# Will this change to a Trainium2 kernel pass its check?

The kernel runs 3 model parts in a row (gptneo, yuan, nllbd) on the 8 cores of one Trainium2 chip. It is written with Tile and Bass and kept as a source tree under src/, which a build step joins into one file. The check builds it, runs it in the instruction-level simulator with the race detector on, and compares the outputs with a reference. The source before the change passes.

## The change

~~~diff
--- a/src/common/arena.py
+++ b/src/common/arena.py
@@ -51,7 +51,7 @@
     "n_out": (R1 + 10 * KB, (512,), BF),
     "n_got": (R1 + 11 * KB, (8, 140), BF),
     "n_mixes": (R1 + 14 * KB, (8, 128), BF),
-    "n_p": (R1 + 16 * KB, (2, 384), F32),
+    "n_p": (R1 + 16 * KB, (2, 384), BF),
     "n_pb": (R1 + 19 * KB, (2, 384), BF),
     "n_pT": (R1 + 21 * KB, (2, 3, 128), BF),
     "n_part": (R1 + 23 * KB, (8, 128), BF),
@@ -112,7 +112,7 @@
     "n_payp": (1, (128,), BF),
     "n_qp": (1, (128,), BF),
     "n_kp": (5, (128,), BF),
-    "n_htp": (1, (4, 128), BF),
+    **{f"n_htp{c}": ((1, 5)[c], (2, 128), BF) for c in range(2)},
     **{f"n_sc{h}": (2 + h, (384,), F32) for h in range(2)},
     **{f"n_dn{h}": (2 + h, (512,), F32) for h in range(2)},
     **{f"n_pt{h}": (4 + h, (3, 128), BF) for h in range(2)},
--- a/src/nllbd/ffn.py
+++ b/src/nllbd/ffn.py
@@ -4,18 +4,22 @@
 def run(core):
     nc, mem, sem = core.nc, core.mem, core.sem
     pe, act, dve, pool = nc.tensor, nc.scalar, nc.vector, nc.gpsimd
+    for c in range(2):
+        pe.wait_ge(sem["n_post"], 8 + 2 * c)
+        for m in range(2):
+            block = mem["n_out"][:, 256 * c + 128 * m : 256 * c + 128 * m + 128]
+            x = pe.transpose(mem[f"n_htp{c}"][:, m, :], block, mem["ident"])
+        x.then_inc(sem["n_ht"], 1)
+        dve.wait_ge(sem["n_ht"], c + 1)
+        dve.tensor_scalar(mem["n_hidT"][:, 2 * c : 2 * c + 2, :], mem[f"n_htp{c}"], 0.0, None, ALU.max).then_inc(sem["n_hid"], 1)
+    pe.wait_ge(sem["n_w_down"], 16)
     for m in range(4):
-        pe.wait_ge(sem["n_post"], 8 if m < 2 else 10)
-        x = pe.transpose(mem["n_htp"][:, m, :], mem["n_out"][:, 128 * m : 128 * m + 128], mem["ident"])
-    x.then_inc(sem["n_ht"], 1)
-    dve.wait_ge(sem["n_ht"], 1)
-    dve.tensor_scalar(mem["n_hidT"], mem["n_htp"], 0.0, None, ALU.max).then_inc(sem["n_hid"], 1)
-    pe.wait_ge(sem["n_w_down"], 16)
-    pe.wait_ge(sem["n_hid"], 1)
-    for n in range(2):
-        for m in range(4):
+        if m % 2 == 0:
+            pe.wait_ge(sem["n_hid"], m // 2 + 1)
+        for n in range(2):
             x = pe.matmul(mem[f"n_dn{n}"], mem["n_hidT"][:, m, :], mem["n_w_down"][:, m, 512 * n : 512 * n + 512], start=m == 0, stop=m == 3)
-        x.then_inc(sem["n_dn"], 1)
+            if m == 3:
+                x.then_inc(sem["n_dn"], 1)
     part = mem["n_part"].rearrange("p s f -> p (s f)")
     act.wait_ge(sem["n_dn"], 1)
     act.copy(part[:, 0:512], mem["n_dn0"]).then_inc(sem["n_dna"], 1)
--- a/src/nllbd/plan.py
+++ b/src/nllbd/plan.py
@@ -4,7 +4,7 @@
 SEMS += ["n_ht", "n_hid", "n_dn", "n_dna", "n_dnv", "n_y2", "n_y2e", "n_w_o", "n_w_up", "n_w_co", "n_w_down"]
 SITES = ("a", "c", "m")
 SLOTS = [f"n_pay_{s}" for s in SITES] + ["n_mix_a", "n_mix_c", "n_parts", "n_y2_all"]
-MEM, W_CK, W_CV, W_QKV, W_CQ = 25, 26, 27, 31, 35
+MEM, W_CK, W_CV, W_QKV, W_CQ = 25, 26, 27, 32, 35
 WIDTH = {"a": 384, "c": 128, "m": 512}
 COL = {"a": 0, "c": 384, "m": 512}
 BIAS = {"a": "nllbd_b_q", "c": "nllbd_b_cq", "m": "nllbd_b_up"}
@@ -16,10 +16,10 @@
 def projections(core):
     w = core.mem["n_w_qkv"]
     loads = [(w[:, :, 128 * i : 128 * i + 128], rows(core, n), []) for i, n in enumerate("qkv")]
-    return loads, [(core.mem["n_w_cq"], rows(core, "cq"), [("y_mixes", ARRIVED)])]
+    return loads + [(core.mem["n_w_cq"], rows(core, "cq"), [("y_mixes", ARRIVED)])]
 def late_loads(core, site):
     act, mem, sem = core.nc.scalar, core.mem, core.sem
     act.wait_ge(sem[f"n_pay_{site}"], ARRIVED)
-    for n in {"a": ("o", "down"), "c": ("co", "up")}[site]:
+    for n in {"a": ("o", "up"), "c": ("co", "down")}[site]:
         act.dma_start(mem["n_w_" + n], rows(core, n)).then_inc(sem["n_w_" + n], 16)
 
--- a/src/schedule.py
+++ b/src/schedule.py
@@ -51,9 +51,7 @@
     values.run(core, 1, range(4))
     values.close(core, 1)
     values.send(core)
-    prepare.row(core, 0, 0)
-    prepare.row(core, 0, 1)
-    warm.run(core, 4, "warm", core.mem["y_v1"][:, 0, :])
+    warm.run(core, 18, "warm", core.mem["y_v1"][:, 0, :])
     output.run(core, 0)
     norms.send(core, 0, core.mem["y1_own"][:, 0:128], core.mem["y1_own"][:, 0:128])
     output.run(core, 1)
@@ -61,7 +59,8 @@
     mem = core.mem
     w = mem["n_w_qkv"].rearrange("p r n -> p (r n)")[:, 0:512]
     nllbd.late_loads(core, "a")
-    warm.run(core, 8, "n_rowp", w)
+    prepare.row(core, 0, 0)
+    prepare.row(core, 0, 1)
     norms.project(core, 0)
     attend.queries(core, 0)
     attend.run(core, 0)
@@ -72,17 +71,17 @@
     norms.send(core, 1, mem["n_x"], mem["n_x_bf"])
     residual.keep(core, 0)
     nllbd.late_loads(core, "c")
-    warm.run(core, 10, "warm", w)
+    prepare.row(core, 2, 0)
+    warm.run(core, 2, "warm", w)
     norms.project(core, 1)
     attend.queries(core, 1)
     attend.run(core, 1)
-    prepare.row(core, 2, 0)
-    warm.run(core, 4, "warm", w)
+    prepare.row(core, 2, 1)
+    warm.run(core, 2, "warm", w)
     residual.add(core, 1)
     norms.send(core, 2, mem["n_x"], mem["n_x_bf"])
     residual.keep(core, 1)
-    prepare.row(core, 2, 1)
-    warm.run(core, 6, "warm", w)
+    warm.run(core, 14, "warm", w)
     norms.project(core, 2)
     output.spread(core)
     ffn.run(core)
--- a/src/yuan/plan.py
+++ b/src/yuan/plan.py
@@ -3,7 +3,6 @@
 SEMS += ["y_qx", "y_soft", "y_exp", "y_dg", "y_pv", "y_pn", "y_mx", "y_mix", "y_out", "y_y1", "y_res"]
 SLOTS = ["y_mixes", "y_y1_all"]
 K0, W_QKV, K1, V0, W_O, SOURCES, V1 = 8, 12, 15, 19, 23, 25, 28
-NEXT = 31
 BANKS = 32
 def cache(core, which, chunk):
     src = core.ins[f"yuan_{which}_past"][:, :, :, :].rearrange("(n l) h (s j) e -> (l h s) n (j e)", l=2, j=4)
@@ -20,5 +19,5 @@
     for c in range(2):
         cols = ins["yuan_w_o"][:, bass.ds(pid * 128 + 1024 * c, 128)].rearrange("(k p) n -> p k n", p=128)
         w_o.append((mem["y_w_o"][:, :, c, :], cols, [("y_proj", 2)]))
-    return k[:4] + w + k[4:] + v[:4] + w_o + sources + v[4:7] + projections[0] + v[7:] + projections[1]
+    return k[:4] + w + k[4:] + v[:4] + w_o + sources + v[4:] + projections
 
--- a/src/yuan/values.py
+++ b/src/yuan/values.py
@@ -9,7 +9,7 @@
         pe.wait_ge(sem["y_soft"], 8 * s + 8)
         pe.wait_ge(sem["y_qkv"], 2)
     for c in chunks:
-        i = (V0, V1)[s] + c + (3 if 4 * s + c == 7 else 0)
+        i = (V0, V1)[s] + c
         pe.wait_ge(sem[RING_NAMES[i % RING]], 16 * (i // RING + 1))
         for g in range(8 * c, 8 * c + 8):
             for j in range(4):
~~~

## Review

The diff changes the type of n_p, splits n_htp over banks 1 and 5, renumbers ring loads and moves prepare.row calls. The start is src/common/arena.py, the first hunk's file: where do n_p and the weight tiles lie?

~~~text
$ cat -n src/common/arena.py | sed -n '1,80p'
1	from src.common.types import BF, F32
2	KB = 1024
3	R1, R2, R3, R4, R5, R6, R7, R8 = (k * KB for k in (0, 32, 64, 88, 120, 152, 160, 162))
4	TOP = 204 * KB
5	REGIONS = {
6	    "g_w_up": (R1, (16, 1024), BF),
7	    "g_w_down": (R2, (8, 2048), BF),
8	    "y_k0": (R4, (32, 512), BF),
9	    "y_w_qkv": (R3, (16, 3, 256), BF),
10	    "y_k1": (R1, (32, 512), BF),
11	    "y_v0": (R2, (32, 512), BF),
12	    "y_v1": (R5, (32, 512), BF),
13	    "y_w_o": (R3, (16, 2, 128), BF),
14	    "n_w_qkv": (R3 + 8 * KB, (8, 384), BF),
15	    **{f"n_w_{n}": (R3 + k * KB, (8, 128), BF) for n, k in (("o", 14), ("ck", 16), ("cv", 18), ("cq", 20), ("co", 22))},
16	    "n_w_up": (R4, (8, 512), BF),
17	    "n_w_down": (R4 + 8 * KB, (4, 1024), BF),
18	    "n_memT": (R4 + 22 * KB, (8, 3, 128), BF),
19	    "y_qx": (R6, (32, 128), BF),
20	    "y_px": (R7, (2, 32, 4, 4), BF),
21	}
22	GPTNEO = {
23	    "g_x": (R8, (2048,), BF),
24	    "g_xn": (R8 + 4 * KB, (2048,), BF),
25	    "g_hT": (R8 + 8 * KB, (16, 128), BF),
26	    "g_hidT": (R8 + 12 * KB, (8, 128), BF),
27	    "g_part": (R8 + 14 * KB, (8, 256), BF),
28	    "g_got": (R8 + 18 * KB, (8, 256), BF),
29	}
30	YUAN = {
31	    "y_y0T": (R8, (16, 128), BF),
32	    "y_t1": (R8 + 4 * KB, (4, 2, 64), F32),
33	    "y_t2": (R8 + 6 * KB, (4, 2, 64), F32),
34	    "y_qkv": (R8 + 8 * KB, (6, 128), BF),
35	    "y_qm": (R8 + 9 * KB + 512, (2, 128), BF),
36	    "y_km": (R8 + 10 * KB, (2, 128), BF),
37	    "y_vT": (R8 + 10 * KB + 512, (2, 128), BF),
38	    "y_diag": (R8 + 11 * KB, (128,), BF),
39	    "y_pv": (R8 + 14 * KB, (2, 128), F32),
40	    "y_s": (R8 + 12 * KB, (132,), F32),
41	    "y_p": (R8 + 12 * KB + 544, (132,), F32),
42	    "y_pb": (R8 + 13 * KB + 128, (128,), BF),
43	    "y_pt": (R8 + 13 * KB + 384, (4, 32), BF),
44	    "y_sq": (R8 + 14 * KB, (2048,), BF),
45	    "y_mix": (R8 + 18 * KB, (8, 2, 128), BF),
46	}
47	NLLBD = {
48	    "n_mem": (R8, (3, 1024), BF),
49	    "n_rows": (R1, (2, 1024), F32),
50	    "n_z": (R1 + 8 * KB, (512,), F32),
51	    "n_out": (R1 + 10 * KB, (512,), BF),
52	    "n_got": (R1 + 11 * KB, (8, 140), BF),
53	    "n_mixes": (R1 + 14 * KB, (8, 128), BF),
54	    "n_p": (R1 + 16 * KB, (2, 384), F32),
55	    "n_pb": (R1 + 19 * KB, (2, 384), BF),
56	    "n_pT": (R1 + 21 * KB, (2, 3, 128), BF),
57	    "n_part": (R1 + 23 * KB, (8, 128), BF),
58	    "n_parts": (R1 + 25 * KB, (8, 128), BF),
59	    "y2": (R1 + 27 * KB, (8, 128), BF),
60	    "n_hidT": (R1 + 29 * KB, (4, 128), BF),
61	    "n_x": (R1 + 30 * KB, (128,), F32),
62	    "n_x_bf": (R1 + 30 * KB + 512, (128,), BF),
63	    "n_x_lo": (R1 + 30 * KB + 768, (128,), BF),
64	    "n_y2_own": (R1 + 31 * KB, (128,), BF),
65	    "n_qT": (R1 + 31 * KB + 256, (128,), BF),
66	    "n_kT": (R1 + 31 * KB + 512, (128,), BF),
67	    "n_mix_own": (R1 + 31 * KB + 768, (128,), BF),
68	    "n_pay": (R4 + 28 * KB, (140,), BF),
69	    "n_ckT": (R4 + 29 * KB, (384,), BF),
70	    "n_cv": (R4 + 30 * KB, (3, 128), BF),
71	}
72	KEPT = {
73	    "y0": (R8 + 22 * KB, (8, 256), BF),
74	    "y1": (R8 + 26 * KB, (8, 256), BF),
75	    "brow": (R8 + 30 * KB, (3072,), BF),
76	    "y0_own": (R8 + 36 * KB, (256,), BF),
77	    "y_mix_own": (R8 + 36 * KB + 512, (2, 128), BF),
78	    "y1_own": (R8 + 37 * KB, (256,), BF),
79	    "y0_res": (R8 + 37 * KB + 512, (2, 128), BF),
80	    "x_own": (R8 + 38 * KB, (256,), BF),
~~~

The lines place n_p at R1 plus 16 KB, the attention weights from R3 plus 8 KB, and n_w_up and n_w_down over y_k0 at R4. They show no PSUM banks. Further down the same file: who shares banks 1 and 5 with the two halves of n_htp, and where does n_rowp lie?

~~~text
$ cat -n src/common/arena.py | sed -n '81,150p'
81	    "vrow": (R8 + 38 * KB + 512, (128,), BF),
82	    "mask": (R8 + 38 * KB + 768, (128,), BF),
83	    "ident": (R8 + 39 * KB, (128,), BF),
84	    "ones": (R8 + 39 * KB + 256, (128,), BF),
85	    "cs": (R8 + 39 * KB + 512, (2, 64), BF),
86	    "vec": (R8 + 40 * KB, (96,), F32),
87	    "vec_bf": (R8 + 40 * KB + 384, (96,), BF),
88	    "small": (R8 + 40 * KB + 576, (40,), F32),
89	    "half": (R8 + 40 * KB + 736, (1,), F32),
90	    "gown": (R8 + 40 * KB + 768, (3,), F32),
91	}
92	SBUF = REGIONS | GPTNEO | YUAN | NLLBD | KEPT
93	PSUM = {
94	    "vec_p": (7, (96,), BF),
95	    "cs_p": (7, (128,), F32),
96	    **{f"t{i}": (i, (4, 128), BF) for i in range(4)},
97	    **{f"g_dn{i}": (i, (2, 256), F32) for i in range(4)},
98	    **{f"g_up{i}": (4 + i, (4, 128), F32) for i in range(2)},
99	    "g_y0": (6, (256,), F32),
100	    **{f"y_kt{i}": ((4, 5, 7)[i], (2, 512), BF) for i in range(3)},
101	    "y_qk": (6, (4, 2, 64), F32),
102	    "y_v": (0, (256,), F32),
103	    "y_tp": (1, (6, 128), BF),
104	    "y_sn": (1, (2, 128), F32),
105	    "y_pn": (1, (128,), F32),
106	    **{f"y_sc{i}": (2 + i, (4, 4, 32), F32) for i in range(2)},
107	    **{f"y_mx{i}": ((0, 6)[i], (128,), F32) for i in range(2)},
108	    **{f"y_y1{c}": (2 + c, (128,), F32) for c in range(2)},
109	    "n_u0": (0, (256,), F32),
110	    "n_u1": (4, (256,), F32),
111	    "n_mx": (0, (128,), F32),
112	    "n_payp": (1, (128,), BF),
113	    "n_qp": (1, (128,), BF),
114	    "n_kp": (5, (128,), BF),
115	    "n_htp": (1, (4, 128), BF),
116	    **{f"n_sc{h}": (2 + h, (384,), F32) for h in range(2)},
117	    **{f"n_dn{h}": (2 + h, (512,), F32) for h in range(2)},
118	    **{f"n_pt{h}": (4 + h, (3, 128), BF) for h in range(2)},
119	    "n_rowp": (6, (512,), F32),
120	    **{f"n_memp{c}": ((4, 5, 7)[c], (8, 128), BF) for c in range(3)},
121	    "n_memk": (3, (384,), F32),
122	    "n_memv": (7, (3, 128), F32),
123	    "n_y": (7, (128,), F32),
124	    "warm": (5, (512,), F32),
125	}
~~~

The diff moves prepare.row and warm.run in src/schedule.py. Which stages stand around those moved lines, and in what order?

~~~text
$ cat -n src/schedule.py | sed -n '1,80p'
1	from src.common import consts, exchange, stream, vectors, warm
2	from src.gptneo import down, norm, reduce, up
3	from src.gptneo import plan as gptneo
4	from src.nllbd import attend, ffn, prepare, residual, sources
5	from src.nllbd import norm as norms
6	from src.nllbd import plan as nllbd
7	from src.yuan import keys, output, project, rotary, scores, softmax, values
8	from src.yuan import plan as yuan
9	SEMS = consts.NAMES + stream.RING_NAMES + vectors.NAMES + gptneo.SEMS + yuan.SEMS + nllbd.SEMS
10	SLOTS = exchange.SLOTS + gptneo.SLOTS + yuan.SLOTS + nllbd.SLOTS
11	def run(core):
12	    gptneo.load_input(core)
13	    vectors.load(core)
14	    loads = gptneo.stream(core)
15	    stream.issue(core, loads, 0)
16	    stream.issue(core, loads + yuan.stream(core, core.nc.sync.partition_id(), nllbd.sources(core), nllbd.projections(core)), len(loads))
17	    consts.build(core)
18	    pid = core.nc.gpsimd.partition_id()
19	    norm.run(core)
20	    gptneo.own_input(core, pid)
21	    vectors.own_gains(core, pid)
22	    consts.build_late(core)
23	    up.run(core)
24	    vectors.spread_turns(core)
25	    down.run(core)
26	    reduce.send_parts(core)
27	    keys.transpose(core, range(0, 8))
28	    reduce.run(core)
29	    output.residual(core, pid)
30	    keys.transpose(core, range(8, 16))
31	    project.run(core)
32	    rotary.turn(core)
33	    rotary.flip(core)
34	    rotary.expand(core, 0)
35	    scores.new(core)
36	    for n in range(16, 32):
37	        scores.cached(core, 0, [2 * n - 32, 2 * n - 31])
38	        keys.transpose(core, [n])
39	    rotary.expand(core, 1)
40	    softmax.run(core, 0)
41	    scores.cached(core, 1, range(16))
42	    softmax.new_value(core, 0)
43	    sources.flip(core)
44	    scores.cached(core, 1, range(16, 32))
45	    values.run(core, 0, range(4))
46	    softmax.run(core, 1)
47	    sources.keys(core)
48	    sources.values(core)
49	    values.close(core, 0)
50	    softmax.new_value(core, 1)
51	    values.run(core, 1, range(4))
52	    values.close(core, 1)
53	    values.send(core)
54	    prepare.row(core, 0, 0)
55	    prepare.row(core, 0, 1)
56	    warm.run(core, 4, "warm", core.mem["y_v1"][:, 0, :])
57	    output.run(core, 0)
58	    norms.send(core, 0, core.mem["y1_own"][:, 0:128], core.mem["y1_own"][:, 0:128])
59	    output.run(core, 1)
60	def decode(core):
61	    mem = core.mem
62	    w = mem["n_w_qkv"].rearrange("p r n -> p (r n)")[:, 0:512]
63	    nllbd.late_loads(core, "a")
64	    warm.run(core, 8, "n_rowp", w)
65	    norms.project(core, 0)
66	    attend.queries(core, 0)
67	    attend.run(core, 0)
68	    prepare.row(core, 1, 0)
69	    prepare.row(core, 1, 1)
70	    warm.run(core, 4, "warm", w)
71	    residual.add(core, 0)
72	    norms.send(core, 1, mem["n_x"], mem["n_x_bf"])
73	    residual.keep(core, 0)
74	    nllbd.late_loads(core, "c")
75	    warm.run(core, 10, "warm", w)
76	    norms.project(core, 1)
77	    attend.queries(core, 1)
78	    attend.run(core, 1)
79	    prepare.row(core, 2, 0)
80	    warm.run(core, 4, "warm", w)
~~~

The PSUM map puts n_htp0 in bank 1 beside n_payp and n_qp, n_htp1 in bank 5 beside n_kp, n_pt1 and warm, and n_rowp alone with y_mx1, y_qk and g_y0 in bank 6. The schedule calls prepare.row; what does it wait for, read and overwrite?

~~~text
$ cat -n src/nllbd/prepare.py | sed -n '1,40p'
1	from src.common.stream import RING, RING_NAMES
2	from src.common.vectors import ROWS, WIDTHS, first
3	from src.nllbd.plan import BIAS, COL, SITES, W_CQ, W_QKV, WIDTH
4	VECTORS = [(f"nllbd_g_{s}", f"nllbd_b_{s}") for s in SITES]
5	def row(core, i, j):
6	    pe, act, mem, sem = core.nc.tensor, core.nc.scalar, core.mem, core.sem
7	    site = SITES[i]
8	    w, ps, cols = mem[("n_w_qkv", "n_w_cq", "n_w_up")[i]], mem["n_rowp"][:, : WIDTH[site]], slice(COL[site], COL[site] + WIDTH[site])
9	    for load in (range(W_QKV, W_QKV + 3), [W_CQ], [])[i]:
10	        pe.wait_ge(sem[RING_NAMES[load % RING]], 16 * (load // RING + 1))
11	    if i == 2:
12	        pe.wait_ge(sem["n_w_up"], 16)
13	    pe.wait_ge(sem["y_mix"], 2)
14	    pe.wait_ge(sem["n_rowe"], 2 * i + j)
15	    pe.wait_ge(sem["n_meme"], 5)
16	    at = first(ROWS, VECTORS[i][j])
17	    for r in range(8):
18	        vec = mem["vec_bf"][:, at + r : at + r + 1].to_broadcast([128, 128])
19	        x = pe.matmul(ps, vec, w[:, r, :], start=r == 0, stop=r == 7 and j == 0)
20	    if j == 1:
21	        b = first(WIDTHS, BIAS[site])
22	        x = pe.matmul(ps, mem["ones"][0:1, :], mem["brow"][0:1, b : b + WIDTH[site]], start=False, stop=True)
23	    x.then_inc(sem["n_rows"], 1)
24	    act.wait_ge(sem["n_rows"], 2 * i + j + 1)
25	    act.copy(mem["n_rows"][:, j, cols], ps).then_inc(sem["n_rowe"], 1)
~~~

prepare.row waits for ring counts of W_QKV and W_CQ, n_w_up, y_mix 2, n_rowe 2i+j and n_meme 5, and writes bank 6 on the tensor engine. The diff renumbers ring loads and drops NEXT: who uses NEXT, RING, the W_ constants, and the semaphores n_rowe, n_rows, n_meme and y_mix?

~~~text
$ grep -rnE '\bNEXT\b|BANKS|\bRING\b|W_QKV|W_CQ|W_CK|W_CV|\bMEM\b|n_rowe|n_rows|n_meme|"y_mix"|ARRIVED =' src
src/gptneo/down.py:1:from src.common.stream import RING, RING_NAMES
src/gptneo/down.py:11:        pe.wait_ge(sem[RING_NAMES[(DOWN + c) % RING]], 16 * ((DOWN + c) // RING + 1))
src/gptneo/up.py:1:from src.common.stream import RING, RING_NAMES
src/gptneo/up.py:15:        pe.wait_ge(sem[RING_NAMES[(UP + c) % RING]], 16 * ((UP + c) // RING + 1))
src/nllbd/norm.py:29:    w, rows = mem[("n_w_qkv", "n_w_cq", "n_w_up")[i]], mem["n_rows"][:, :, COL[site] : COL[site] + WIDTH[site]]
src/nllbd/norm.py:37:    dve.wait_ge(sem["n_rowe"], 2 * i + 2)
src/nllbd/sources.py:1:from src.common.stream import RING, RING_NAMES
src/nllbd/sources.py:3:from src.nllbd.plan import MEM, W_CK, W_CV
src/nllbd/sources.py:6:    pe.wait_ge(sem[RING_NAMES[MEM % RING]], 16 * (MEM // RING + 1))
src/nllbd/sources.py:15:        act.copy(mem["n_memT"][:, :, c, :], mem[f"n_memp{c}"]).then_inc(sem["n_meme"], 1)
src/nllbd/sources.py:18:    pe.wait_ge(sem[RING_NAMES[W_CK % RING]], 16 * (W_CK // RING + 1))
src/nllbd/sources.py:19:    pe.wait_ge(sem["n_meme"], 3)
src/nllbd/sources.py:26:    act.copy(mem["n_ckT"], mem["n_memk"]).then_inc(sem["n_meme"], 1)
src/nllbd/sources.py:29:    pe.wait_ge(sem[RING_NAMES[W_CV % RING]], 16 * (W_CV // RING + 1))
src/nllbd/sources.py:30:    pe.wait_ge(sem["n_meme"], 4)
src/nllbd/sources.py:38:    act.copy(mem["n_cv"], mem["n_memv"]).then_inc(sem["n_meme"], 1)
src/nllbd/plan.py:2:SEMS = ["n_rows", "n_rowe", "n_mem", "n_meme", "n_pay", "n_payt", "n_paye", "n_payc", "n_stat", "n_u", "n_post"]
src/nllbd/plan.py:7:MEM, W_CK, W_CV, W_QKV, W_CQ = 25, 26, 27, 31, 35
src/nllbd/prepare.py:1:from src.common.stream import RING, RING_NAMES
src/nllbd/prepare.py:3:from src.nllbd.plan import BIAS, COL, SITES, W_CQ, W_QKV, WIDTH
src/nllbd/prepare.py:9:    for load in (range(W_QKV, W_QKV + 3), [W_CQ], [])[i]:
src/nllbd/prepare.py:10:        pe.wait_ge(sem[RING_NAMES[load % RING]], 16 * (load // RING + 1))
src/nllbd/prepare.py:13:    pe.wait_ge(sem["y_mix"], 2)
src/nllbd/prepare.py:14:    pe.wait_ge(sem["n_rowe"], 2 * i + j)
src/nllbd/prepare.py:15:    pe.wait_ge(sem["n_meme"], 5)
src/nllbd/prepare.py:23:    x.then_inc(sem["n_rows"], 1)
src/nllbd/prepare.py:24:    act.wait_ge(sem["n_rows"], 2 * i + j + 1)
src/nllbd/prepare.py:25:    act.copy(mem["n_rows"][:, j, cols], ps).then_inc(sem["n_rowe"], 1)
src/nllbd/attend.py:27:        pe.wait_ge(sem["n_meme"], 5)
src/common/arena.py:45:    "y_mix": (R8 + 18 * KB, (8, 2, 128), BF),
src/common/arena.py:49:    "n_rows": (R1, (2, 1024), F32),
src/common/stream.py:1:RING = 8
src/common/stream.py:2:RING_NAMES = [f"ring{i}" for i in range(RING)]
src/common/stream.py:6:        if i >= RING:
src/common/stream.py:7:            sync.wait_ge(core.sem[RING_NAMES[i % RING]], 16 * (i // RING))
src/common/stream.py:10:        sync.dma_start(dst, src).then_inc(core.sem[RING_NAMES[i % RING]], 16)
src/common/exchange.py:2:ARRIVED = 16
src/common/exchange.py:3:LANDING = ["g_got", "y0", "y_mix", "y1", "n_got", "n_mixes", "n_parts", "y2"]
src/yuan/output.py:3:from src.common.stream import RING, RING_NAMES
src/yuan/output.py:14:    acc, mix, w = mem[f"y_y1{c}"], mem["y_mix"], mem["y_w_o"][:, :, c, :]
(59 lines in all)
~~~

src/common/stream.py:6-7 waits for the previous load on a ring before each issue with i >= RING. norm.py:37 waits n_rowe at 2i+2. What do the attention writers of n_p require of its type, and who touches banks 1 and 5?

~~~text
$ cat -n src/nllbd/attend.py | sed -n '1,80p'
1	from src.common.types import ACT, ALU, FREE
2	from src.common.exchange import gather
3	BLOCKS = (1, 3)
4	FLIPPED = (2, 1)
5	def queries(core, i):
6	    nc, mem, sem = core.nc, core.mem, core.sem
7	    pe, act, dve = nc.tensor, nc.scalar, nc.vector
8	    if i == 0:
9	        pe.wait_ge(sem["mask"], 2)
10	        for h in range(2):
11	            pe.matmul(mem[f"n_sc{h}"][:, :128], mem["ident"], mem["mask"], start=True, stop=False)
12	    pe.wait_ge(sem["n_post"], (2, 6)[i])
13	    for b, bank in ((0, "n_qp"), (1, "n_kp"))[: FLIPPED[i]]:
14	        pe.transpose(mem[bank], mem["n_out"][:, 128 * b : 128 * b + 128], mem["ident"]).then_inc(sem["n_flip"], 1)
15	    act.wait_ge(sem["n_flip"], 2 * i + 1)
16	    act.activation(mem["n_qT"], mem["n_qp"], ACT.Copy, scale=0.125).then_inc(sem["n_flipe"], 1)
17	    if i == 0:
18	        dve.wait_ge(sem["n_flip"], 2)
19	        dve.tensor_copy(mem["n_kT"], mem["n_kp"]).then_inc(sem["n_flipe"], 1)
20	def run(core, i):
21	    nc, mem, sem = core.nc, core.mem, core.sem
22	    pe, act, dve, pool = nc.tensor, nc.scalar, nc.vector, nc.gpsimd
23	    n, kT, small = 128 * BLOCKS[i], mem[("n_kT", "n_ckT")[i]], mem["small"]
24	    value = (lambda c: mem["n_out"][:, 256:384]) if i == 0 else (lambda c: mem["n_cv"][:, c, :])
25	    pe.wait_ge(sem["n_flipe"], (2, 3)[i])
26	    if i == 1:
27	        pe.wait_ge(sem["n_meme"], 5)
28	    for h in range(2):
29	        hs = slice(64 * h, 64 * h + 64)
30	        pe.matmul(mem[f"n_sc{h}"][:, :n], mem["n_qT"][hs, :], kT[hs, :], start=i == 1, stop=True).then_inc(sem["n_sc"], 1)
31	    for h in range(2):
32	        dve.wait_ge(sem["n_sc"], 2 * i + h + 1)
33	        dve.reduce_max(small[:, 32 + h : 33 + h], mem[f"n_sc{h}"][:, :n], FREE, negate=True).then_inc(sem["n_max"], 1)
34	    for h in range(2):
35	        act.wait_ge(sem["n_max"], 2 * i + h + 1)
36	        act.activation(mem["n_p"][:, h, :n], mem[f"n_sc{h}"][:, :n], ACT.Exp, bias=small[:, 32 + h : 33 + h], accum_out=small[:, 34 + h : 35 + h]).then_inc(sem["n_exp"], 1)
37	    for h in range(2):
38	        dve.wait_ge(sem["n_exp"], 2 * i + h + 1)
39	        dve.reciprocal(small[:, 36 + h : 37 + h], small[:, 34 + h : 35 + h]).then_inc(sem["n_prob"], 1)
40	        dve.wait_ge(sem["n_prob"], 4 * i + 2 * h + 1)
41	        dve.tensor_scalar(mem["n_pb"][:, h, :n], mem["n_p"][:, h, :n], small[:, 36 + h : 37 + h], None, ALU.mult).then_inc(sem["n_prob"], 1)
42	        pe.wait_ge(sem["n_prob"], 4 * i + 2 * h + 2)
43	        for c in range(BLOCKS[i]):
44	            x = pe.transpose(mem[f"n_pt{h}"][:, c, :], mem["n_pb"][:, h, 128 * c : 128 * c + 128], mem["ident"])
45	        x.then_inc(sem["n_pt"], 1)
46	    act.wait_ge(sem["n_pt"], 2 * i + 1)
47	    act.copy(mem["n_pT"][:, 0, : BLOCKS[i], :], mem["n_pt0"][:, : BLOCKS[i], :]).then_inc(sem["n_pte"], 1)
48	    dve.wait_ge(sem["n_pt"], 2 * i + 2)
49	    dve.tensor_copy(mem["n_pT"][:, 1, : BLOCKS[i], :], mem["n_pt1"][:, : BLOCKS[i], :]).then_inc(sem["n_ptv"], 1)
50	    pe.wait_ge(sem["n_post"], (4, 6)[i])
51	    for h in range(2):
52	        hs = slice(64 * h, 64 * h + 64)
53	        pe.wait_ge(sem[("n_pte", "n_ptv")[h]], i + 1)
54	        for c in range(BLOCKS[i]):
55	            x = pe.matmul(mem["n_mx"][hs, :], value(c)[:, hs], mem["n_pT"][:, h, c, :], start=c == 0, stop=c == BLOCKS[i] - 1)
56	    x.then_inc(sem["n_mix"], 1)
57	    act.wait_ge(sem["n_mix"], i + 1)
58	    if i == 1:
59	        act.wait_ge(sem["sent"], 96)
60	    act.copy(mem["n_mix_own"], mem["n_mx"]).then_inc(sem["n_mixe"], 1)
61	    pool.wait_ge(sem["n_mixe"], i + 1)
62	    gather(core, mem["n_mixes"], mem["n_mix_own"], ("n_mix_a", "n_mix_c")[i], "sent", "R p f -> S p R f")
~~~

In attend.py n_p is written at line 36 and read at line 41 with the sum in small, and PE waits n_ptv at line 53 after n_pt1 of bank 5 is read. norm.py is named by the grep at lines 29 and 37: how do its n_post increments match the waits 8 and 10, and what orders bank 1 once the rows come later?

~~~text
$ cat -n src/nllbd/norm.py | sed -n '1,75p'
1	from src.common.exchange import ARRIVED, gather
2	from src.common.types import ACT, ALU, F32
3	from src.nllbd.plan import COL, SITES, WIDTH
4	BEFORE = (3, 5, 7)
5	def send(core, i, x, x_bf):
6	    nc, mem, sem = core.nc, core.mem, core.sem
7	    pe, act, dve, pool = nc.tensor, nc.scalar, nc.vector, nc.gpsimd
8	    pay = mem["n_pay"]
9	    for eng in (pe, dve):
10	        eng.wait_ge(*((sem["y_y1"], 1) if i == 0 else (sem["n_xc"], 2 * i - (eng is pe))))
11	    for eng in (act, dve):
12	        eng.wait_ge(sem["sent"], 16 * BEFORE[i])
13	    pe.transpose(mem["n_payp"], x_bf, mem["ident"]).then_inc(sem["n_payt"], 1)
14	    act.wait_ge(sem["gown"], 1)
15	    act.wait_ge(sem["n_payt"], i + 1)
16	    act.activation(pay[:, 0:128], mem["n_payp"], ACT.Copy, scale=mem["gown"][:, i : i + 1]).then_inc(sem["n_paye"], 1)
17	    dve.bn_stats(pay.bitcast(F32)[:, 64:70], x).then_inc(sem["n_pay"], 1)
18	    pool.wait_ge(sem["n_paye"], i + 1)
19	    pool.wait_ge(sem["n_pay"], i + 1)
20	    gather(core, mem["n_got"].bitcast(F32), pay.bitcast(F32), f"n_pay_{SITES[i]}", "sent", "R p f -> S p R f")
21	PIECES = (((0, 256), (256, 384)), ((0, 128),), ((0, 256), (256, 512)))
22	POSTS = (0, 4, 6, 10)
23	US = (0, 2, 3)
24	def project(core, i):
25	    nc, mem, sem = core.nc, core.mem, core.sem
26	    pe, dve, pool = nc.tensor, nc.vector, nc.gpsimd
27	    site = SITES[i]
28	    got, small, u, z = mem["n_got"], mem["small"], (mem["n_u0"], mem["n_u1"]), mem["n_z"]
29	    w, rows = mem[("n_w_qkv", "n_w_cq", "n_w_up")[i]], mem["n_rows"][:, :, COL[site] : COL[site] + WIDTH[site]]
30	    dve.wait_ge(sem[f"n_pay_{site}"], ARRIVED)
31	    dve.bn_aggr(small[:, 16:18], got.bitcast(F32)[:, :, 64:70]).then_inc(sem["n_stat"], 1)
32	    dve.wait_ge(sem["n_stat"], 3 * i + 1)
33	    dve.tensor_scalar(small[:, 18:19], small[:, 17:18], 1e-5, None, ALU.add).then_inc(sem["n_stat"], 1)
34	    pool.wait_ge(sem["n_stat"], 3 * i + 2)
35	    pool.tensor_tensor(small[:, 19:20], small[:, 18:19], mem["half"], ALU.pow).then_inc(sem["n_stat"], 1)
36	    pe.wait_ge(sem[f"n_pay_{site}"], ARRIVED)
37	    dve.wait_ge(sem["n_rowe"], 2 * i + 2)
38	    for j, (a, b) in enumerate(PIECES[i]):
39	        at = POSTS[i] + 2 * j
40	        for r in range(8):
41	            x = pe.matmul(u[j][:, : b - a], got[:, r, 0:128], w[:, r, a:b], start=r == 0, stop=r == 7)
42	        x.then_inc(sem["n_u"], 1)
43	        dve.wait_ge(sem["n_u"], US[i] + j + 1)
44	        dve.scalar_tensor_tensor(z[:, a:b], rows[:, 0, a:b], small[:, 16:17], u[j][:, : b - a], ALU.mult, ALU.subtract, reverse1=True).then_inc(sem["n_post"], 1)
45	        dve.wait_ge(sem["n_post"], at + 1)
46	        dve.wait_ge(sem["n_stat"], 3 * i + 3)
47	        dve.scalar_tensor_tensor(mem["n_out"][:, a:b], z[:, a:b], small[:, 19:20], rows[:, 1, a:b], ALU.mult, ALU.add).then_inc(sem["n_post"], 1)
~~~

norm.py:22 and 38-47 raise n_post to 8 after columns 0 to 255 and 10 after 256 to 511, which is what the ffn halves wait for. src/yuan/plan.py, in the diff, builds the stream: what does each load wait for, now that y_v1's last chunk precedes the n_w_qkv loads?

~~~text
$ cat -n src/yuan/plan.py | sed -n '1,24p'
1	import concourse.bass as bass
2	SEMS = ["y_kt", "y_kta", "y_ktv", "y_norm", "y_tp", "y_hTa", "y_hTv", "y_proj", "y_rot", "y_qkv", "y_q", "y_qe", "y_sn", "y_sc"]
3	SEMS += ["y_qx", "y_soft", "y_exp", "y_dg", "y_pv", "y_pn", "y_mx", "y_mix", "y_out", "y_y1", "y_res"]
4	SLOTS = ["y_mixes", "y_y1_all"]
5	K0, W_QKV, K1, V0, W_O, SOURCES, V1 = 8, 12, 15, 19, 23, 25, 28
6	NEXT = 31
7	BANKS = 32
8	def cache(core, which, chunk):
9	    src = core.ins[f"yuan_{which}_past"][:, :, :, :].rearrange("(n l) h (s j) e -> (l h s) n (j e)", l=2, j=4)
10	    dst = core.mem[f"y_{which}{chunk // 4}"]
11	    return dst[:, 8 * (chunk % 4) : 8 * (chunk % 4) + 8, :], src[:, 8 * chunk : 8 * chunk + 8, :]
12	def stream(core, pid, sources, projections):
13	    mem, ins = core.mem, core.ins
14	    w = [(mem["y_w_qkv"][:, :, i, :], ins[f"yuan_w_{n}"][:, :].rearrange("(k p) n -> p k n", p=128), []) for i, n in enumerate("qkv")]
15	    k = [(*cache(core, "k", c), []) for c in range(8)]
16	    k[4][2].append(("g_up", 2))
17	    v = [(*cache(core, "v", c), []) for c in range(8)]
18	    v[0][2].append(("g_dn", 4))
19	    w_o = []
20	    for c in range(2):
21	        cols = ins["yuan_w_o"][:, bass.ds(pid * 128 + 1024 * c, 128)].rearrange("(k p) n -> p k n", p=128)
22	        w_o.append((mem["y_w_o"][:, :, c, :], cols, [("y_proj", 2)]))
23	    return k[:4] + w + k[4:] + v[:4] + w_o + sources + v[4:7] + projections[0] + v[7:] + projections[1]
~~~

Line 23 with the diff gives V1 loads at 28 to 31, n_w_qkv at 32 to 34 and n_w_cq at 35, as the constants say, and w_o still waits y_proj 2. The earlier grep was cut: do other files use NEXT, n_htp, n_p, n_rowp, warm or the late weights?

~~~text
$ grep -rnE '\bNEXT\b|n_htp|"n_p"|n_rowp|y_mx\{|"y_mx|"y_mix"|"y_pn"|"n_post"|"n_ht"|"n_hid"|"n_up|"n_w_|late_loads|"warm"|y_k0|y_y1\{' src
src/nllbd/norm.py:29:    w, rows = mem[("n_w_qkv", "n_w_cq", "n_w_up")[i]], mem["n_rows"][:, :, COL[site] : COL[site] + WIDTH[site]]
src/nllbd/norm.py:44:        dve.scalar_tensor_tensor(z[:, a:b], rows[:, 0, a:b], small[:, 16:17], u[j][:, : b - a], ALU.mult, ALU.subtract, reverse1=True).then_inc(sem["n_post"], 1)
src/nllbd/norm.py:45:        dve.wait_ge(sem["n_post"], at + 1)
src/nllbd/norm.py:47:        dve.scalar_tensor_tensor(mem["n_out"][:, a:b], z[:, a:b], small[:, 19:20], rows[:, 1, a:b], ALU.mult, ALU.add).then_inc(sem["n_post"], 1)
src/nllbd/sources.py:22:        pe.matmul(mem["n_memk"], mem["n_w_ck"][:, r, :], mem["n_memT"][:, r].rearrange("p c t -> p (c t)"), start=r == 0, stop=False)
src/nllbd/sources.py:34:            pe.matmul(mem["n_memv"][:, c, :], mem["n_memT"][:, r, c, :], mem["n_w_cv"][:, r, :], start=c == 0 and r == 0, stop=False, skip_group_check=True)
src/nllbd/plan.py:2:SEMS = ["n_rows", "n_rowe", "n_mem", "n_meme", "n_pay", "n_payt", "n_paye", "n_payc", "n_stat", "n_u", "n_post"]
src/nllbd/plan.py:4:SEMS += ["n_ht", "n_hid", "n_dn", "n_dna", "n_dnv", "n_y2", "n_y2e", "n_w_o", "n_w_up", "n_w_co", "n_w_down"]
src/nllbd/plan.py:14:    w = [(core.mem["n_w_" + n], core.ins["nllbd_w_" + n][:, :].rearrange("(p r) n -> p r n", p=128), [("y_proj", 2)]) for n in ("ck", "cv")]
src/nllbd/plan.py:17:    w = core.mem["n_w_qkv"]
src/nllbd/plan.py:19:    return loads, [(core.mem["n_w_cq"], rows(core, "cq"), [("y_mixes", ARRIVED)])]
src/nllbd/plan.py:20:def late_loads(core, site):
src/nllbd/plan.py:24:        act.dma_start(mem["n_w_" + n], rows(core, n)).then_inc(sem["n_w_" + n], 16)
src/nllbd/ffn.py:8:        pe.wait_ge(sem["n_post"], 8 if m < 2 else 10)
src/nllbd/ffn.py:9:        x = pe.transpose(mem["n_htp"][:, m, :], mem["n_out"][:, 128 * m : 128 * m + 128], mem["ident"])
src/nllbd/ffn.py:10:    x.then_inc(sem["n_ht"], 1)
src/nllbd/ffn.py:11:    dve.wait_ge(sem["n_ht"], 1)
src/nllbd/ffn.py:12:    dve.tensor_scalar(mem["n_hidT"], mem["n_htp"], 0.0, None, ALU.max).then_inc(sem["n_hid"], 1)
src/nllbd/ffn.py:13:    pe.wait_ge(sem["n_w_down"], 16)
src/nllbd/ffn.py:14:    pe.wait_ge(sem["n_hid"], 1)
src/nllbd/ffn.py:17:            x = pe.matmul(mem[f"n_dn{n}"], mem["n_hidT"][:, m, :], mem["n_w_down"][:, m, 512 * n : 512 * n + 512], start=m == 0, stop=m == 3)
src/nllbd/prepare.py:8:    w, ps, cols = mem[("n_w_qkv", "n_w_cq", "n_w_up")[i]], mem["n_rowp"][:, : WIDTH[site]], slice(COL[site], COL[site] + WIDTH[site])
src/nllbd/prepare.py:12:        pe.wait_ge(sem["n_w_up"], 16)
src/nllbd/prepare.py:13:    pe.wait_ge(sem["y_mix"], 2)
src/nllbd/attend.py:12:    pe.wait_ge(sem["n_post"], (2, 6)[i])
src/nllbd/attend.py:36:        act.activation(mem["n_p"][:, h, :n], mem[f"n_sc{h}"][:, :n], ACT.Exp, bias=small[:, 32 + h : 33 + h], accum_out=small[:, 34 + h : 35 + h]).then_inc(sem["n_exp"], 1)
src/nllbd/attend.py:41:        dve.tensor_scalar(mem["n_pb"][:, h, :n], mem["n_p"][:, h, :n], small[:, 36 + h : 37 + h], None, ALU.mult).then_inc(sem["n_prob"], 1)
src/nllbd/attend.py:50:    pe.wait_ge(sem["n_post"], (4, 6)[i])
src/nllbd/residual.py:16:    pe.wait_ge(sem[("n_w_o", "n_w_co")[i]], 16)
src/nllbd/residual.py:19:        x = pe.matmul(acc, mem["n_mixes"][:, r, :], mem[("n_w_o", "n_w_co")[i]][:, r, :], start=False, stop=r == 7)
src/schedule.py:56:    warm.run(core, 4, "warm", core.mem["y_v1"][:, 0, :])
src/schedule.py:62:    w = mem["n_w_qkv"].rearrange("p r n -> p (r n)")[:, 0:512]
src/schedule.py:63:    nllbd.late_loads(core, "a")
src/schedule.py:64:    warm.run(core, 8, "n_rowp", w)
src/schedule.py:70:    warm.run(core, 4, "warm", w)
src/schedule.py:74:    nllbd.late_loads(core, "c")
src/schedule.py:75:    warm.run(core, 10, "warm", w)
src/schedule.py:80:    warm.run(core, 4, "warm", w)
src/schedule.py:85:    warm.run(core, 6, "warm", w)
src/schedule.py:89:    warm.run(core, 10, "n_rowp", w)
(67 lines in all)
~~~

Behind the diff's changed ring numbers stands src/yuan/values.py, whose line 12 changes. What closes banks 0 and 6 there, and which engine increments y_mix?

~~~text
$ cat -n src/yuan/values.py | sed -n '1,60p'
1	from src.common.exchange import gather
2	from src.common.stream import RING, RING_NAMES
3	from src.common.types import ALU
4	from src.yuan.plan import V0, V1
5	def run(core, s, chunks):
6	    pe, mem, sem = core.nc.tensor, core.mem, core.sem
7	    acc, v, px = mem[f"y_mx{s}"], mem[f"y_v{s}"], mem["y_px"]
8	    if chunks[0] == 0:
9	        pe.wait_ge(sem["y_soft"], 8 * s + 8)
10	        pe.wait_ge(sem["y_qkv"], 2)
11	    for c in chunks:
12	        i = (V0, V1)[s] + c + (3 if 4 * s + c == 7 else 0)
13	        pe.wait_ge(sem[RING_NAMES[i % RING]], 16 * (i // RING + 1))
14	        for g in range(8 * c, 8 * c + 8):
15	            for j in range(4):
16	                x = pe.matmul(acc[:, g::32], v[:, g, 128 * j : 128 * j + 128], px[:, s, g, j, :], start=g == j == 0, stop=j == 3, skip_group_check=True)
17	    if chunks[-1] == 3:
18	        x.then_inc(sem["y_mx"], 1)
19	def close(core, s):
20	    dve, mem, sem = core.nc.vector, core.mem, core.sem
21	    dve.wait_ge(sem["y_pv"], s + 1)
22	    dve.wait_ge(sem["y_mx"], s + 1)
23	    own = mem["y_mix_own"].rearrange("p h (s g l) -> p s h g l", s=2, l=2)[:, s]
24	    pv = mem["y_pv"][:, s].rearrange("p (h g l) -> p h g l", h=2, l=2)
25	    dve.tensor_tensor(own, mem[f"y_mx{s}"].rearrange("p (l h g) -> p h g l", l=2, h=2), pv, ALU.add).then_inc(sem["y_mix"], 1)
26	def send(core):
27	    core.nc.gpsimd.wait_ge(core.sem["y_mix"], 2)
28	    own = core.mem["y_mix_own"].rearrange("p h b -> p (h b)")
29	    gather(core, core.mem["y_mix"].rearrange("p r h b -> p r (h b)"), own, "y_mixes", "sent", "R p f -> S p R f")
~~~

values.py:19-29 has the vector engine read y_mx0 and y_mx1 and raise y_mix, which line 13 of prepare.row had the tensor engine await before output.run. src/yuan/output.py, named by the RING grep, now precedes the rows: what does its tensor work wait for, which engines read its banks, and does it order bank 1 before n_payp?

~~~text
$ cat -n src/yuan/output.py | sed -n '1,50p'
1	import concourse.bass as bass
2	from src.common.exchange import ARRIVED, gather
3	from src.common.stream import RING, RING_NAMES
4	from src.yuan.plan import W_O
5	def residual(core, pid):
6	    pool, mem, sem = core.nc.gpsimd, core.mem, core.sem
7	    pool.wait_ge(sem["g_y0_all"], ARRIVED)
8	    y0 = mem["y0"].rearrange("p r f -> p (r f)")
9	    for c in range(2):
10	        i = pool.tensor_copy(mem["y0_res"][:, c, :], y0[:, bass.ds(pid * 128 + 1024 * c, 128)])
11	    i.then_inc(sem["y_res"], 1)
12	def run(core, c):
13	    pe, dve, mem, sem = core.nc.tensor, core.nc.vector, core.mem, core.sem
14	    acc, mix, w = mem[f"y_y1{c}"], mem["y_mix"], mem["y_w_o"][:, :, c, :]
15	    i = W_O + c
16	    pe.wait_ge(sem[RING_NAMES[i % RING]], 16 * (i // RING + 1))
17	    pe.wait_ge(sem["y_soft"], 16)
18	    pe.wait_ge(sem["n_meme"], 5)
19	    pe.wait_ge(sem["y_res"], 1)
20	    pe.matmul(acc, mem["ident"], mem["y0_res"][:, c, :], start=True, stop=False)
21	    pe.wait_ge(sem["y_mixes"], ARRIVED)
22	    for k in range(16):
23	        i = pe.matmul(acc, mix[:, k // 2, k % 2, :], w[:, k, :], start=False, stop=k == 15)
24	    i.then_inc(sem["y_out"], 1)
25	    dve.wait_ge(sem["y_out"], c + 1)
26	    dve.tensor_copy(mem["y1_own"][:, 128 * c : 128 * c + 128], acc).then_inc(sem["y_y1"], 1)
27	def spread(core):
28	    core.nc.gpsimd.wait_ge(core.sem["y_y1"], 2)
29	    gather(core, core.mem["y1"], core.mem["y1_own"], "y_y1_all", "sent", "R p f -> S p R f")
~~~

output.py:17-22 waits y_soft 16, n_meme 5 and y_mixes, and DVE raises y_y1 after values.close. The diff alters the counts and places of warm.run; in src/common/warm.py, imported at schedule.py:1, what does a warm matmul wait for or signal in bank 5?

~~~text
$ cat -n src/common/warm.py | sed -n '1,30p'
1	def run(core, n, bank, data):
2	    pe, mem = core.nc.tensor, core.mem
3	    for _ in range(n):
4	        pe.matmul(mem[bank], mem["ident"], data, start=True, stop=True)
~~~

src/common/warm.py:1-4 shows that warm matmuls signal nothing. Left unread, among others: residual.py, softmax.py, the readers of y_pn and the rest of sources.py. Does the changed kernel pass the check?

## Verdict

1. Ring: yuan/plan.py:23 now gives V1 28-31, n_w_qkv 32-34, n_w_cq 35, matching the changed constants and values.py:12. stream.py:6-7 still waits for each ring's previous load, and w_o's y_proj 2 wait still precedes n_w_qkv on the sync queue.
2. Rows after output.run: output.py:17-21 keeps y_soft 16, n_meme 5 and y_mixes. DVE raises y_y1 after values.close, which waits y_pv 2, and norm.py:10 makes PE wait y_y1 before n_payp in bank 1. That y_pv covers the readers of y_pn is likely, not read.
3. Row(2,0) earlier: late_loads "a" fetches n_w_up, prepare.py:12 waits for it, and n_rowe 4 is met by row(1,1). ACT passes n_pay_a and n_pay_c, whose sends precede the rows, so no cycle appears. n_rows columns are disjoint by site. y_k0 under n_w_up is dead: ACT waited n_payt (norm.py:15), behind PE's score work.
4. Warm bank 5: n_kp is covered by n_flipe 2 (attend.py:25), n_pt1 by n_ptv (attend.py:53), n_memp1 by n_meme 3 (sources.py:19).
5. ffn: n_post 8 and 10 match norm.py:22,39. n_ht and n_hid count 1, 2. The n_htp halves use banks 1 and 5, and the interleaved n_dn sums use banks 2 and 3, with n_dn0 signalled first.
6. n_p in BF shrinks within its place; the sum stays F32 in small and n_pb was already BF, so the added rounding is likely small. This weighs most as value risk, and likely passes.

Forecast: passes.

## The check

~~~text
tile_stack_gptneo_yuan_nllbd.py: 33 modules, 1069 lines
Relative error of output 0 in the simulator: 2.730e-03
Relative error of output 1 in the simulator: 3.998e-03
Relative error of output 2 in the simulator: 6.328e-03
1 passed
~~~

## What the pass rests on

The changed kernel passed with errors of 2.730e-03, 3.998e-03 and 6.328e-03. Row (2,0) now stands before norms.project(1) and reads n_w_up, fetched on the ACT queue. Does the kernel fail when the wait at prepare.py:11-12 is gone, and as a race or as a bad read?

The wait for n_w_up 16 at prepare.py:11-12 orders the ACT-queue load of n_w_up before the tensor matmuls of row (2,0), which the change moves ahead of norms.project(1). norm.py:36-41 has no wait of its own for that weight. Without it, nothing read orders the load with the first read, although the load starts earlier, after n_pay_a. The race detector should report a RaceCondition between the DMA write and the matmul read.

~~~diff
--- a/src/nllbd/prepare.py
+++ b/src/nllbd/prepare.py
@@ -8,8 +8,6 @@
     w, ps, cols = mem[("n_w_qkv", "n_w_cq", "n_w_up")[i]], mem["n_rowp"][:, : WIDTH[site]], slice(COL[site], COL[site] + WIDTH[site])
     for load in (range(W_QKV, W_QKV + 3), [W_CQ], [])[i]:
         pe.wait_ge(sem[RING_NAMES[load % RING]], 16 * (load // RING + 1))
-    if i == 2:
-        pe.wait_ge(sem["n_w_up"], 16)
     pe.wait_ge(sem["y_mix"], 2)
     pe.wait_ge(sem["n_rowe"], 2 * i + j)
     pe.wait_ge(sem["n_meme"], 5)
~~~

The check should fail with a data race, a RaceCondition on n_w_up between the ACT-queue DMA and a tensor matmul of prepare.row.

~~~text
tile_stack_gptneo_yuan_nllbd.py: 33 modules, 1067 lines
E   concourse.bass_interp.WorkerRaceCondition: Worker process crashed during simulation: 2 (exit code 1), 3 (exit code 1), 4 (exit code 1), 5 (exit code 1), 6 (exit code 1), 7 (exit code 1), 8 (exit code 1)
E   Worker 2 raised bass_rust.RaceCondition: Single-core race (core 1)
E   READ(timed_kernel/n_w_up_1647) without proper synchronization with prior op WRITE(timed_kernel/n_w_up_1647) that updates n_w_up to 16, but this READ only waited on n_w_up >= 0. The prior op is SDMA packets on HWDGE queue of Activation (qActDynamicHW) engines 0,1,2,3,4,5,6,7,8,9,10,11,12,13,14,15 (#24 on engine 0).
E   Prior Instruction I-1648 : ACT DMACopy out=[dt.bfloat16@timed_kernel/n_w_up_1647_set:[[4096, 128], [512, 8], [1, 512]]] in=[dt.bfloat16@nllbd_w_up_set:[[512, 128], [65536, 8], [1, 512]]] queue=qActDynamicHW mode=Copy oob_is_err=True cce_op=AluOpType.bypass single_packet=False ant_dge_precooked=True  update:S[n_w_up]+=16 layer=timed_kernel
E   Current Instruction I-1846 :  PE Matmult wait:S[n_meme]>=5 out=[dt.float32@bank6_set:[[512, 128], [1, 512]]] in=[dt.bfloat16@timed_kernel/n_w_up_1647_set:[[4096, 128], [1, 512]], dt.bfloat16@timed_kernel/vec_bf_254_set+80:[[96, 128], [0, 128]]] start_tensor_calc=True stop_tensor_calc=False tile_size=(128, 128) tile_position=(0, 0)  layer=timed_kernel
E   Prior WRITE AP: PhysicalAccessPattern(ap=[[4096, 128], [512, 8], [1, 512]], offset=0, dtype=dt.bfloat16, dynamic_ap_info=None, memref='timed_kernel/n_w_up_1647', memsetref='timed_kernel/n_w_up_1647_set', shape_register=None, bass_ap=None)
E   Current READ AP: PhysicalAccessPattern(ap=[[4096, 128], [1, 512]], offset=0, dtype=dt.bfloat16, dynamic_ap_info=None, memref='timed_kernel/n_w_up_1647', memsetref='timed_kernel/n_w_up_1647_set', shape_register=None, bass_ap=None)
E   Shadow view of prior WRITE:351
E   Shadow view of current READ:682
E   Prior Instruction Traceback:
E     File "test_sim_stack_gptneo_yuan_nllbd.py", line 1161, in test_tile_stack_gptneo_yuan_nllbd
E       _rtest()
E     File "test_sim_stack_gptneo_yuan_nllbd.py", line 867, in test_tile_stack_gptneo_yuan_nllbd
E       _ret = tile_stack_gptneo_yuan_nllbd_kernel(tc, ins, outs)
E     File "src/main.py:24, in tile_stack_gptneo_yuan_nllbd_kernel
E       schedule__decode(core)
E     File "src/schedule.py:61, in schedule__decode
E       nllbd_plan__late_loads(core, "a")
E     File "src/nllbd/plan.py:24, in nllbd_plan__late_loads
E       act.dma_start(mem["n_w_" + n], nllbd_plan__rows(core, n)).then_inc(sem["n_w_" + n], 16)
E   Current Instruction Traceback:
E     File "test_sim_stack_gptneo_yuan_nllbd.py", line 1161, in test_tile_stack_gptneo_yuan_nllbd
E       _rtest()
E     File "test_sim_stack_gptneo_yuan_nllbd.py", line 867, in test_tile_stack_gptneo_yuan_nllbd
E       _ret = tile_stack_gptneo_yuan_nllbd_kernel(tc, ins, outs)
E     File "src/main.py:24, in tile_stack_gptneo_yuan_nllbd_kernel
E       schedule__decode(core)
E     File "src/schedule.py:74, in schedule__decode
E       nllbd_prepare__row(core, 2, 0)
E     File "src/nllbd/prepare.py:17, in nllbd_prepare__row
E       x = pe.matmul(ps, vec, w[:, r, :], start=r == 0, stop=r == 7 and j == 0)
E   caused by RuntimeError: in instruction I-1846: OpDebugInfo(OpDebugInfoData { op_name: None, tensorizer_id: None, filename: Some("tile_stack_gptneo_yuan_nllbd.py"), lineno: Some(561), bass_funcname: Some("nllbd_prepare__row"), kernel_name: Some("test_tile_stack_gptneo_yuan_nllbd:timed_kernel"), 
E   (The other workers' errors are in this exception's `raised`, and on stderr.)
1 failed
~~~

## Why

The change moves prepare.row(core, 2, 0) ahead of norms.project(core, 1) and the n_w_up load from late_loads "c" to late_loads "a" on the ACT queue. The wait for n_w_up 16 at src/nllbd/prepare.py:11-12 stands between that load and the tensor matmuls reading the tile. With only this wait removed, worker 2 raised a RaceCondition: a matmul of that row read n_w_up having waited only on n_w_up >= 0. The runs do not isolate the renumbered ring loads, the split n_htp, the BF n_p, the moved rows 0 or the warm counts; the pass covers them only together. In these runs, the load of n_w_up and the matmuls of row (2, 0) held with the wait for n_w_up 16 between them and raced without it.

Read before the verdict: src/common/arena.py:1-80, src/common/arena.py:81-150, src/schedule.py:1-80, src/nllbd/prepare.py:1-40, src/nllbd/attend.py:1-80, src/nllbd/norm.py:1-75, src/yuan/plan.py:1-24, src/yuan/values.py:1-60, src/yuan/output.py:1-50, src/common/warm.py:1-30.
